# Will this change to a Trainium2 kernel pass its check?

The kernel runs 4 model parts in a row (deberta, fastc, griffin, zamba) on the 8 cores of one Trainium2 chip. It is written with Tile and Bass and kept as a source tree under src/, which a build step joins into one file. The check builds it, runs it in the instruction-level simulator with the race detector on, and compares the outputs with a reference. The source before the change passes.

## The change

~~~diff
--- a/src/common/fold.py
+++ b/src/common/fold.py
@@ -5,23 +5,26 @@
     diag = k.sb(name, [128, n, 128], BF)
     diagonals(k, diag[:], 128, col)
 def jobs(k, out, raw, diag, n_k):
-    def one(kt):
+    def one(kt, act_only=False):
         w, n = raw(), out.shape[2]
         ps = k.ps(BANKS[kt % 2], [128, 512], F32)
         for i, part in enumerate((kt, n_k + kt)):
             k.nc.tensor.matmul(ps[:, :n], lhsT=k[diag][:, part, :], rhs=w[:, part, :], start=i == 0, stop=i == 1)
-        if kt % 2:
+        if kt % 2 or act_only:
             k.nc.scalar.copy(out=out[:, kt, :], in_=ps[:, :n])
         else:
             k.nc.vector.tensor_copy(out=out[:, kt, :], in_=ps[:, :n])
-    return [lambda kt=kt: one(kt) for kt in range(n_k)]
+    return [lambda act_only=False, kt=kt: one(kt, act_only) for kt in range(n_k)]
 def narrow_job(k, out, raw, diag, n_k):
-    def all_tiles():
+    def all_tiles(act_only=False):
         w, n = raw(), out.shape[2]
         ps = k.ps(BANKS[0], [128, n_k, n], F32)
         for kt in range(n_k):
             for i, part in enumerate((kt, n_k + kt)):
                 k.nc.tensor.matmul(ps[:, kt, :], lhsT=k[diag][:, part, :], rhs=w[:, part, :], start=i == 0, stop=i == 1)
-        k.nc.vector.tensor_copy(out=out, in_=ps[:])
+        if act_only:
+            k.nc.scalar.copy(out=out, in_=ps[:])
+        else:
+            k.nc.vector.tensor_copy(out=out, in_=ps[:])
     return all_tiles
 
--- a/src/common/kit.py
+++ b/src/common/kit.py
@@ -24,9 +24,9 @@
         self.nc.scalar.activation(out=self.sb("spare", [128, 1], F32)[:], in_=self["neghalf"][:], func=func)
     def later(self, *jobs):
         self.jobs += jobs
-    def idle(self, count):
+    def idle(self, count, act_only=False):
         for _ in range(min(count, len(self.jobs))):
-            self.jobs.pop(0)()
+            self.jobs.pop(0)(act_only)
     def open(self, *roots, **dsts):
         if self.window:
             self.window.close()
--- a/src/common/norms.py
+++ b/src/common/norms.py
@@ -10,7 +10,8 @@
     nc.vector.tensor_scalar(out=r[:n], in0=var, scalar1=scale, scalar2=eps, op0=ALU.mult, op1=ALU.add)
     nc.gpsimd.tensor_tensor(out=r[:n], in0=r[:n], in1=k["neghalf"][:n], op=ALU.pow)
     return r[:n]
-def layer_stats(k, x, eps, parts=(), add=None, dummies=WARM):
+def layer_stats(k, x, eps, parts=(), add=None, dummies=WARM, jobs=0):
+    k.idle(jobs, True)
     warm.keep(k, WARM_BANK, dummies)
     n, width = x.shape
     st, mv = k.sb("ln_stats", [128, width // CHUNK, 6], F32), k.sb("ln_mv", [128, 2], F32)
--- a/src/fastc/tail.py
+++ b/src/fastc/tail.py
@@ -3,7 +3,7 @@
 from src.fastc.config import D, EPS, OWN
 def run(k):
     x4 = k["f_x4"]
-    mean, rstd = norms.layer_stats(k, x4[:], EPS)
+    mean, rstd = norms.layer_stats(k, x4[:], EPS, dummies=2, jobs=5)
     n, y1 = k.sb("f_n5", [OWN, D], F32), k.sb("y1", [OWN, D])
     norms.affine(k, y1[:], n[:], x4[:], mean, rstd, k["f_gout"][:], k["f_bout"][:])
 
--- a/src/griffin/inproj.py
+++ b/src/griffin/inproj.py
@@ -9,15 +9,15 @@
     channels.expect(k, root, h=k.sb("g_h", [128, KB // 2, 2 * 768])[:], rs=k.sb("g_rs", [1, 768], F32)[:], **more)
 def gather(k):
     nc, y1 = k.nc, k["y1"]
-    (y1T, parts), sq, ss = norms.pair_tile(k, "g_y1T", KB, OWN), k.sb("f_n5", [OWN, BLOCK], F32), k.sb("ln_mv", [128, 2], F32)
+    y1T, sq, ss = k.sb("g_y1T", [128, KB // 2, OWN, 2]), k.sb("f_n5", [OWN, BLOCK], F32), k.sb("ln_mv", [128, 2], F32)
     def evac(lo, ps):
-        for f in range(KB):
-            nc.vector.tensor_copy(out=parts[f], in_=ps[:, f, :])
-    norms.turn(k, Banks(k, [4]), y1[:], KB, evac)
-    k.window.post("h", y1T, repeat="R p k f -> S p k (R f)")
+        nc.vector.tensor_copy(out=y1T[:].rearrange("p k t j -> p k j t"), in_=ps[:].rearrange("p (k j) t -> p k j t", j=2))
+    norms.turn(k, Banks(k, [6]), y1[:], KB, evac)
+    k.window.post("h", y1T[:].rearrange("p k t j -> p k (t j)"), repeat="R p k f -> S p k (R f)")
     nc.scalar.activation(out=sq[:], in_=y1[:], func=AF.Square, accum_out=ss[:OWN, 0:1])
+    k.idle(3, True)
     rstd = norms.rstd_of(k, ss[:OWN, 0:1], OWN, EPS, 1.0 / BLOCK)
-    ps, row = k.ps(5, [128, OWN], F32), k.sb("g_row", [1, OWN], F32)
+    ps, row = k.ps(7, [128, OWN], F32), k.sb("g_row", [1, OWN], F32)
     nc.tensor.matmul(ps[:1], lhsT=rstd, rhs=k["ident32"][:OWN, :OWN], start=True, stop=True)
     nc.vector.tensor_copy(out=row[:], in_=ps[:1])
     k.window.post("rs", row[:], repeat="R p t -> S p (R t)")
--- a/src/schedule.py
+++ b/src/schedule.py
@@ -70,27 +70,27 @@
     f_conv.run(k)
     g_inputs.fold_weights(k)
     f_ffn.second(k, lambda: k.idle(4))
+    z_inputs.fold_weights(k)
     k.t["y1_part"] = export.rows(k, 1, 96, 512)
     g_inproj.expect(k, k["y1_part"], **z_inproj.destinations(k))
     f_tail.run(k)
 def griffin(k):
-    z_inputs.fold_weights(k)
     g_inproj.gather(k)
     g_inproj.prepare(k)
-    k.idle(8)
+    k.idle(9)
     g_inproj.spread(k)
     g_inproj.residual(k)
     parts = [g_inproj.project(k, half) for half in range(2)]
     k.window.deliver(k["y1"][:])
     k.table(AF.Exp)
-    k.idle(4)
+    k.idle(7)
     sums = [g_recurrent.gates(k, half, banks) for half, banks in enumerate(((0, 1, 2), (3, 6, 7)))]
     for half in range(2):
         g_recurrent.scan(k, half, sums[half], *parts[half])
-    k.idle(2)
+    warm.keep(k, 4, 16)
     for half in range(2):
         g_output.project(k, half)
-        k.idle(2)
+        warm.keep(k, 4, 6)
     export.store(k, 1, k["y1_part"])
     k.t["g_hiddens"] = hiddens = [g_mlp.Hidden(k, half, banks) for banks in [Banks(k, [0, 1, 2, 3])] for half in range(2)]
     hiddens[0].begin()
--- a/src/zamba/plan.py
+++ b/src/zamba/plan.py
@@ -8,7 +8,7 @@
 def spans():
     s = Span
     out = [
-        s("z_h", KB * ROW, "f.end", "z.ssd"), s("z_ss8", 2 * ROW, "f.end", "z.proj"), s("z_x", 2 * ROW, "z.proj", "z.out"), s("z_wf", KB * COLS * 2, "g.in", "z.ssd"), s("z_gains", 2 * KB * 256, "f.qkv", "z.ssd"),
+        s("z_h", KB * ROW, "f.end", "z.ssd"), s("z_ss8", 2 * ROW, "f.end", "z.proj"), s("z_x", 2 * ROW, "z.proj", "z.out"), s("z_wf", KB * COLS * 2, "f.end", "z.ssd"), s("z_gains", 2 * KB * 256, "f.qkv", "z.ssd"),
         s("z_diag", TAPS * TILES * 256, "f.qkv", "z.conv"), s("z_mask", 256, "d.end", "z.ssd"), s("z_sel", HEADS * 256, "d.end", "z.ssd"), s("z_run3", ROW, "d.end", "z.ssd"), s("z_dskip", HEADS * 256, "f.qkv", "z.ssd"), s("z_one", 4 * TOKENS, "d.end", "z.ssd"),
         s("z_negA", 4, "f.qkv", "z.ssd"), s("z_skip", 4 * HEADS, "f.qkv"), s("z_dtw", 2 * KB * HEADS * 2, "d.mlp", "z.in"), s("z_skip16", 2 * HEADS, "d.out", "f.qkv"),
         s("z_gz", 2 * HEADS * ROW, "z.conv", "z.ssd"), s("z_gzo", 2 * HEADS * ROW, "z.conv", "z.ssd"), s("z_t", 2 * ROW, "z.conv", copies=3), s("z_th", 2 * ROW, "z.conv", copies=3), s("z_rest", 2 * ROW, "z.conv"), s("z_mid", ROW, "z.conv"), s("z_u", TILES * (TOKENS + PAD + 1) * 2, "z.proj", "z.conv"),
~~~

## Review

The diff moves z_inputs.fold_weights ahead of the export rows and f_tail.run, and starts the span of z_wf at f.end. Starting from the hunk of src/schedule.py: in which order do the fold calls and idle calls run around f_ffn.second and griffin?

~~~text
$ cat -n src/schedule.py | sed -n '1,80p'
1	from contextlib import ExitStack
2	from src.common import consts, export, mlp, warm
3	from src.common.arena import Arena, Banks
4	from src.common.counts import CountSets
5	from src.common.kit import AF, Kit
6	from src.common.stream import Stream
7	from src.deberta import attention as d_attention
8	from src.deberta import inputs as d_inputs
9	from src.deberta import mlp as d_mlp
10	from src.deberta import output as d_output
11	from src.deberta import plan as d_plan
12	from src.deberta import qkv as d_qkv
13	from src.deberta.config import STAGES as D_STAGES
14	from src.fastc import attention as f_attention
15	from src.fastc import conv as f_conv
16	from src.fastc import ffn as f_ffn
17	from src.fastc import inputs as f_inputs
18	from src.fastc import output as f_output
19	from src.fastc import plan as f_plan
20	from src.fastc import qkv as f_qkv
21	from src.fastc import tail as f_tail
22	from src.fastc.config import STAGES as F_STAGES
23	from src.griffin import inproj as g_inproj
24	from src.griffin import inputs as g_inputs
25	from src.griffin import mlp as g_mlp
26	from src.griffin import output as g_output
27	from src.griffin import plan as g_plan
28	from src.griffin import recurrent as g_recurrent
29	from src.griffin.config import STAGES as G_STAGES
30	from src.zamba import inproj as z_inproj
31	from src.zamba import inputs as z_inputs
32	from src.zamba import output as z_output
33	from src.zamba import plan as z_plan
34	from src.zamba import ssd as z_ssd
35	from src.zamba.config import STAGES as Z_STAGES
36	STAGES = D_STAGES + F_STAGES + G_STAGES + Z_STAGES
37	def load_inputs(k):
38	    d_inputs.load(k)
39	    f_inputs.load(k)
40	def load_later_inputs(k):
41	    g_inputs.load(k)
42	    z_inputs.load(k)
43	def build_griffin(k):
44	    k["g_cols_"].build(k, 4)
45	    g_inputs.build(k)
46	def build_zamba(k):
47	    k["z_cols_"].build(k, 6)
48	    z_inputs.build(k)
49	def deberta(k):
50	    d_inputs.turn_x(k)
51	    d_qkv.first(k)
52	    d_attention.run(k, lambda: load_later_inputs(k))
53	    f_inputs.patterns(k)
54	    f_inputs.spread_tables(k)
55	    d_output.run(k)
56	    rest = d_mlp.run(k, lambda: z_inputs.load_steps(k), lambda: f_inputs.turn(k))
57	    z_inputs.patterns(k)
58	    return rest
59	def fastc(k, rest):
60	    y0 = export.rows(k, 0, 96, 768)
61	    f_qkv.expect(k, y0)
62	    def behind_norm():
63	        rest()
64	        f_inputs.build(k)
65	    f_ffn.first(k, lambda: build_griffin(k), behind_norm)
66	    f_qkv.run(k, lambda: build_zamba(k))
67	    f_attention.run(k)
68	    export.store(k, 0, y0)
69	    f_output.run(k)
70	    f_conv.run(k)
71	    g_inputs.fold_weights(k)
72	    f_ffn.second(k, lambda: k.idle(4))
73	    k.t["y1_part"] = export.rows(k, 1, 96, 512)
74	    g_inproj.expect(k, k["y1_part"], **z_inproj.destinations(k))
75	    f_tail.run(k)
76	def griffin(k):
77	    z_inputs.fold_weights(k)
78	    g_inproj.gather(k)
79	    g_inproj.prepare(k)
80	    k.idle(8)
~~~

The lines place z_inputs.fold_weights first in griffin, after f_tail.run at line 75; line 72 hands k.idle(4) to f_ffn.second, called after the Griffin folds are queued at line 71 and before the Zamba folds are. Following the fold_weights name in the diff: what does z_inputs.fold_weights allocate, queue and read?

~~~text
$ cat -n src/zamba/inputs.py | sed -n '1,75p'
1	from src.common.fold import gains, jobs, narrow_job
2	from src.common.kit import AF, ALU, F32
3	from src.common.taps import diagonals
4	from src.common.stream import Bundle
5	from src.zamba.config import CH, COLS, HEADS, KB, STATE, TAPS, TILES, TOKENS
6	from src.zamba.plan import columns
7	from src.zamba.ssd import ROWS
8	FAR = -1.0e30
9	def load(k):
10	    k.t["z_cols_"] = cols = columns(k)
11	    small = Bundle(k, "z_small")
12	    cols.load(k, small)
13	    small.dma_start(out=k.sb("z_skip16", [128, HEADS])[:], in_=k.ins["zamba_skip"].partition_broadcast(128))
14	    small.start()
15	def load_steps(k):
16	    tiny = Bundle(k, "z_tiny", k.nc.gpsimd)
17	    tiny.dma_start(out=k.sb("z_dtw", [128, 2 * KB, HEADS])[:], in_=k.ins["zamba_w_dt"].rearrange("(k p) n -> p k n", p=128))
18	    tiny.start()
19	def patterns(k):
20	    nc = k.nc
21	    mask = k.sb("z_mask", [128, 128])
22	    nc.gpsimd.memset(mask[:], 0.0)
23	    nc.gpsimd.affine_select(out=mask[:], in_=mask[:], pattern=[[1, 128]], compare_op=ALU.is_ge, fill=FAR, base=0, channel_multiplier=-1)
24	    sel = k.sb("z_sel", [ROWS, HEADS, 128])
25	    nc.gpsimd.memset(sel[:], 0.0)
26	    for q in range(0, ROWS, 32):
27	        nc.gpsimd.tensor_copy(out=sel[q : q + HEADS], in_=k["ident"][:HEADS, :HEADS].unsqueeze(2).broadcast_to([HEADS, HEADS, 128]))
28	    nc.gpsimd.memset(k.sb("z_run3", [ROWS, TOKENS])[:], 0.0)
29	    nc.gpsimd.memset(k.sb("z_one", [HEADS, TOKENS], F32)[:], 1.0)
30	def build(k):
31	    nc, cols = k.nc, k["z_cols_"]
32	    nc.vector.tensor_copy(out=k.sb("z_skip", [128, HEADS], F32)[:], in_=k["z_skip16"][:])
33	    diagonals(k, k.sb("z_dskip", [128, HEADS, 128])[:], 128, lambda h: k["z_skip"][:, h : h + 1])
34	    gains(k, "z_gains", 2 * KB, lambda i: cols.at("g_a", i))
35	    diag = k.sb("z_diag", [128, TILES, TAPS, 128])
36	    for i in range(TILES):
37	        diagonals(k, diag[:, i], 128, lambda j: cols.at(f"taps{i}", j))
38	    neg = k.sb("z_negA", [HEADS, 1], F32)
39	    nc.scalar.activation(out=neg[:], in_=cols.at("a_log"), func=AF.Exp)
40	    nc.vector.tensor_scalar(out=neg[:], in0=neg[:], scalar1=-1.0, scalar2=None, op0=ALU.mult)
41	def fold_weights(k):
42	    wf = k.sb("z_wf", [128, KB, COLS])
43	    def part(at, n):
44	        return wf[:, :, at : at + n]
45	    k.later(*jobs(k, part(CH, CH), lambda: k.stream.get("z_v"), "z_gains", KB))
46	    k.later(*jobs(k, part(2 * CH, 2 * STATE), lambda: k.stream.get("z_pg"), "z_gains", KB))
47	    k.later(narrow_job(k, part(2 * CH + 2 * STATE, HEADS), lambda: k["z_dtw"], "z_gains", KB))
48	    k.later(*jobs(k, part(0, CH), lambda: k.stream.get("z_z"), "z_gains", KB))
~~~

Lines 45 to 48 show jobs that read stream entries z_v, z_pg, z_z and the tile z_dtw, and fill z_wf from k.sb at line 42. From those calls: which stream entries, idle calls and later calls exist in src, and in which files?

~~~text
$ grep -rnE 'stream\.|\.idle\(|\.later\(|\bSTAGES =|\.free_at|layer_stats\(|def get|fold_weights|BANKS =|WARM_BANK =|WARM =' src
src/griffin/config.py:10:STAGES = ["g.in", "g.proj", "g.gate", "g.scan", "g.out", "g.mlp", "g.down", "g.end"]
src/griffin/output.py:6:    every, nc, cols, w, here = k[f"g_t{half}"], k.nc, k["g_cols_"], k.stream.get("g_wo"), slice(half * HALF, (half + 1) * HALF)
src/griffin/inputs.py:29:def fold_weights(k):
src/griffin/inputs.py:31:    k.later(*jobs(k, wf, lambda: k.stream.get("g_yu"), "g_gains", KB))
src/griffin/mlp.py:14:        accumulate(k.nc, ps[:], [(k.stream.get("g_gu")[:, f, at : at + 128], k[f"g_hall{self.half}"][:, f, :]) for f in range(KD)])
src/griffin/mlp.py:39:        k, w, hid, part = self.k, self.k.stream.get("g_down"), self.hid, self.k.sb("g_part", [128, KD, HALF])
src/griffin/recurrent.py:7:    w, every, out = k.stream.get("g_ri"), k[f"g_u{half}"], []
src/deberta/config.py:10:STAGES = ["d.in", "d.qkv", "d.attn", "d.out", "d.mlp", "d.end"]
src/deberta/output.py:7:    nc, w = k.nc, k.stream.get("d_wo")
src/deberta/output.py:17:    mean, rstd = norms.layer_stats(k, y[:], EPS, parts, k["d_xown"][:])
src/deberta/inputs.py:22:    k.stream.advance("d.in", count=1, queue=nc.scalar)
src/deberta/inputs.py:34:    k.stream.advance("d.in")
src/deberta/mlp.py:10:        return k.stream.get(f"d_up{c // 2}")[:, kt, c % 2 * CHUNK : (c % 2 + 1) * CHUNK]
src/deberta/mlp.py:11:    block = Block("d_up", up, [k.stream.get(f"d_up{i}") for i in range(3)], lambda m: k.stream.get(f"d_down{m // 8}")[:, m % 8, :], KD, KF, AF.Gelu_apprx_tanh, k["d_bups"], (k["d_ba"], k["d_bdown"]))
src/deberta/mlp.py:13:    k.stream.advance("d.end")
src/deberta/mlp.py:16:    mean, rstd = norms.layer_stats(k, y[:], EPS, parts, k["d_x1"][:], 0)
src/deberta/attention.py:29:    tiles = [k[n] for n in ("d_k0", "d_k1", "d_q0", "d_q1", "d_va", "d_xT", "d_xq")] + [*k["d_bands"], out, *banks, k.stream.get("d_qkv"), k["d_cols"]]
src/deberta/attention.py:32:    k.stream.advance("d.out", k["d_mixr"][0:1, 0, 0, 0:16], 3)
src/deberta/attention.py:34:    k.stream.advance("d.out")
src/deberta/qkv.py:8:    (at, n), w = PARTS[i], k.stream.get("d_qkv")
src/deberta/qkv.py:11:    (at, n), w = PARTS[i], k.stream.get("d_qkv")
src/deberta/qkv.py:36:    va, w = k.sb("d_va", [128, 6, WID]), k.stream.get("d_qkv")
src/schedule.py:36:STAGES = D_STAGES + F_STAGES + G_STAGES + Z_STAGES
src/schedule.py:71:    g_inputs.fold_weights(k)
src/schedule.py:72:    f_ffn.second(k, lambda: k.idle(4))
src/schedule.py:77:    z_inputs.fold_weights(k)
src/schedule.py:80:    k.idle(8)
src/schedule.py:86:    k.idle(4)
src/schedule.py:90:    k.idle(2)
src/schedule.py:93:        k.idle(2)
src/schedule.py:103:    k.idle(len(k.jobs))
src/schedule.py:110:            k.stream.advance("z.proj", k["z_h"][0:1, 0, 0:16])
src/common/arena.py:5:BANKS = 8
src/common/stream.py:39:    def get(self, name):
src/common/fold.py:3:BANKS = (4, 5)
src/common/norms.py:5:WARM_BANK, WARM = 3, 9
src/common/norms.py:13:def layer_stats(k, x, eps, parts=(), add=None, dummies=WARM):
src/fastc/config.py:6:STAGES = ["f.ffn1", "f.qkv", "f.attn", "f.out", "f.conv", "f.ffn2", "f.end"]
src/fastc/output.py:5:    parts, w, got = pieces(k, (0,), WIN, D), k.stream.get("f_wo"), k["f_mixr"]
src/fastc/tail.py:6:    mean, rstd = norms.layer_stats(k, x4[:], EPS)
(60 lines in all)
~~~

The grep named src/common/arena.py for the bank count, src/common/norms.py:5 with warm bank 3, and src/common/fold.py:3 with banks 4 and 5, but printed 40 of 60 lines, so stream users may be missing from it. Following k.sb and k.ps in the diff: how does src/common/arena.py place tiles?

~~~text
$ cat -n src/common/arena.py | sed -n '1,80p'
1	import random
2	from concourse import bass
3	SBUF_BYTES = 192 * 1024
4	BANK_BYTES = 2048
5	BANKS = 8
6	ALIGN = 32
7	TRIES = 400
8	class Span:
9	    def __init__(self, name, nbytes, first, last=None, copies=1):
10	        self.name, self.first, self.last, self.copies = name, first, last or first, copies
11	        self.nbytes = -(-nbytes // ALIGN) * ALIGN
12	def lay_out(spans, stages):
13	    at = {s: i for i, s in enumerate(stages)}
14	    named = {}
15	    for s in spans:
16	        one = named.setdefault(s.name, (s.nbytes, s.copies, []))
17	        assert one[:2] == (s.nbytes, s.copies) and at[s.first] <= at[s.last], s.name
18	        one[2].append((at[s.first], at[s.last]))
19	    def size(item):
20	        return item[1][0] * item[1][1]
21	    def life(item):
22	        return sum(b - a + 1 for a, b in item[1][2])
23	    seed = random.Random(1)
24	    for _ in range(TRIES):
25	        by_size, by_life, noise = seed.uniform(0.5, 2.5), seed.uniform(0, 3), seed.uniform(0, 1)
26	        order = sorted(named.items(), key=lambda x: -(size(x) ** by_size) * life(x) ** by_life * seed.uniform(1 - noise / 2, 1 + noise))
27	        plan, peak = place(order)
28	        if peak <= SBUF_BYTES:
29	            return plan
30	    use = [sum(size(item) for item in named.items() if any(a <= i <= b for a, b in item[1][2])) // 1024 for i in range(len(stages))]
31	    raise AssertionError(f"no plan fits: KB used by stage are {dict(zip(stages, use))}")
32	def place(items):
33	    placed, plan = [], {}
34	    for name, (nbytes, copies, lives) in items:
35	        size = nbytes * copies
36	        busy = sorted((o, o + n) for o, n, other in placed if any(x <= b and a <= y for a, b in lives for x, y in other))
37	        off = 0
38	        for lo, hi in busy:
39	            if off + size <= lo:
40	                break
41	            off = max(off, hi)
42	        placed.append((off, size, lives))
43	        plan[name] = (off, nbytes, copies)
44	    return plan, max(o + n for o, n, _ in placed)
45	class Arena:
46	    def __init__(self, tc, stack, spans, stages):
47	        self.plan = lay_out(spans, stages)
48	        self.turn = {}
49	        self.sbuf = stack.enter_context(tc.tile_pool(name="arena", bufs=1))
50	        self.psum = stack.enter_context(tc.tile_pool(name="banks", bufs=1, space=bass.MemoryType.PSUM))
51	    def sb(self, name, shape, dtype):
52	        off, nbytes, copies = self.plan[name]
53	        i = self.turn.get(name, 0)
54	        self.turn[name] = i + 1
55	        return self.sbuf.tile(shape, dtype, name=f"{name}_{i}", tag=f"{name}_{i}", offset=off + nbytes * (i % copies))
56	    def ps(self, bank, shape, dtype):
57	        i = self.turn["bank"] = self.turn.get("bank", 0) + 1
58	        return self.psum.tile(shape, dtype, name=f"ps{i}", tag=f"ps{i}", offset=bank * BANK_BYTES)
59	class Banks:
60	    def __init__(self, kit, banks, width=1):
61	        self.kit, self.banks, self.width, self.i = kit, banks, width, 0
62	    def take(self, shape, dtype):
63	        bank = self.banks[self.i % len(self.banks)]
64	        self.i += 1
65	        return self.kit.ps(bank, shape, dtype)
~~~

Following the stream.get lines of src/zamba/inputs.py: how does src/common/stream.py place its entries, at which stages does it load and release them, and does get demand an order?

~~~text
$ cat -n src/common/stream.py | sed -n '1,80p'
1	from src.common.arena import Span
2	from src.common.kit import BF
3	SEMAPHORES = 16
4	PIECE_BYTES = 2048
5	DMA_DONE = 16
6	class Load:
7	    def __init__(self, name, shape, pieces, when, until):
8	        self.name, self.shape, self.when, self.until, self.nbytes = name, shape, when, until, 2
9	        for d in shape[1:]:
10	            self.nbytes *= d
11	        self.pieces = [p for piece in pieces for p in split(*piece)]
12	    def span(self):
13	        return Span("w_" + self.name, self.nbytes, self.when, self.until)
14	def split(where, src):
15	    tiles = src.shape[1]
16	    step = max(1, PIECE_BYTES // (2 * src.shape[2]))
17	    first = where[1].start or 0
18	    for lo in range(0, tiles, step):
19	        hi = min(tiles, lo + step)
20	        yield (where[0], slice(first + lo, first + hi), *where[2:]), src[:, lo:hi, :]
21	class Stream:
22	    def __init__(self, kit, loads):
23	        self.kit, self.loads, self.tiles, self.turn = kit, list(loads), {}, 0
24	        self.sems = [kit.tc.alloc_semaphore(f"ring{i}") for i in range(SEMAPHORES)]
25	    def advance(self, stage, after=None, count=99, queue=None):
26	        if after is not None:
27	            tick = self.kit.sb("tick", [1, 16], after.dtype)
28	            self.kit.nc.sync.dma_start(out=tick[:, : after.shape[-1]], in_=after)
29	        while self.loads and self.loads[0].when == stage and count:
30	            self.start(self.loads.pop(0), queue or self.kit.nc.sync)
31	            count -= 1
32	    def start(self, load, queue):
33	        k, sem = self.kit, self.sems[self.turn % SEMAPHORES]
34	        self.turn += 1
35	        tile = self.tiles[load.name] = k.sb("w_" + load.name, load.shape, BF)
36	        with k.tc.tile_critical(name="load_" + load.name, done={(sem, DMA_DONE * len(load.pieces)): [tile]}):
37	            for where, src in load.pieces:
38	                queue.dma_start(out=tile[where], in_=src).then_inc(sem, DMA_DONE)
39	    def get(self, name):
40	        return self.tiles[name]
41	class Bundle:
42	    def __init__(self, kit, name, queue=None):
43	        self.kit, self.name, self.queue, self.moves = kit, name, queue or kit.nc.sync, []
44	    def dma_start(self, *, out, in_):
45	        self.moves.append((out, in_))
46	    def start(self):
47	        tc = self.kit.tc
48	        sem = tc.alloc_semaphore(self.name)
49	        tiles = [self.kit.owner[n] for n in dict.fromkeys(out.tensor.name for out, _ in self.moves)]
50	        with tc.tile_critical(name=self.name, done={(sem, DMA_DONE * len(self.moves)): tiles}):
51	            for out, in_ in self.moves:
52	                self.queue.dma_start(out=out, in_=in_).then_inc(sem, DMA_DONE)
~~~

src/common/arena.py:33-44 guarantees two spans separate bytes where their stage ranges meet, and lets them share bytes otherwise; src/common/stream.py:29-36 allocates a load when its stage is advanced, and get at line 40 looks up the tile of a load already started, in any order. The diff moves z_wf in src/zamba/plan.py: from which stage to which do z_v, z_pg, z_z and z_dtw live?

~~~text
$ cat -n src/zamba/plan.py | sed -n '1,50p'
1	from src.common import rms
2	from src.common.arena import Span
3	from src.common.columns import Columns, row, rows_of
4	from src.common.kit import ds
5	from src.common.stream import Load
6	from src.zamba.config import CH, COLS, D, HEADS, INNER, KB, PAD, STATE, TAPS, TILES, TOKENS
7	ROW = TOKENS * 2
8	def spans():
9	    s = Span
10	    out = [
11	        s("z_h", KB * ROW, "f.end", "z.ssd"), s("z_ss8", 2 * ROW, "f.end", "z.proj"), s("z_x", 2 * ROW, "z.proj", "z.out"), s("z_wf", KB * COLS * 2, "g.in", "z.ssd"), s("z_gains", 2 * KB * 256, "f.qkv", "z.ssd"),
12	        s("z_diag", TAPS * TILES * 256, "f.qkv", "z.conv"), s("z_mask", 256, "d.end", "z.ssd"), s("z_sel", HEADS * 256, "d.end", "z.ssd"), s("z_run3", ROW, "d.end", "z.ssd"), s("z_dskip", HEADS * 256, "f.qkv", "z.ssd"), s("z_one", 4 * TOKENS, "d.end", "z.ssd"),
13	        s("z_negA", 4, "f.qkv", "z.ssd"), s("z_skip", 4 * HEADS, "f.qkv"), s("z_dtw", 2 * KB * HEADS * 2, "d.mlp", "z.in"), s("z_skip16", 2 * HEADS, "d.out", "f.qkv"),
14	        s("z_gz", 2 * HEADS * ROW, "z.conv", "z.ssd"), s("z_gzo", 2 * HEADS * ROW, "z.conv", "z.ssd"), s("z_t", 2 * ROW, "z.conv", copies=3), s("z_th", 2 * ROW, "z.conv", copies=3), s("z_rest", 2 * ROW, "z.conv"), s("z_mid", ROW, "z.conv"), s("z_u", TILES * (TOKENS + PAD + 1) * 2, "z.proj", "z.conv"),
15	        s("z_uc", TILES * ROW, "z.conv", "z.ssd"), s("z_dt", 2 * ROW, "z.proj", "z.ssd", copies=4), s("z_run", 64, "z.conv", "z.ssd"),
16	        s("z_G", 384 * 2, "z.conv", "z.ssd"), s("z_fade", HEADS * 384 * 2, "z.conv", "z.ssd"), s("z_link", HEADS * 384 * 2, "z.conv", "z.ssd"),
17	        s("z_vd", 2 * HEADS * 256, "z.conv", "z.ssd"), s("z_mg", HEADS * 512, "z.ssd", copies=2), s("z_mo", HEADS * 256, "z.ssd", "z.out", copies=2),
18	        s("z_part", 8 * ROW, "z.out", copies=2), s("z_got", 8 * ROW, "z.proj", "z.end", copies=2), s("z_xrows", 2 * ROW, "z.ssd", "z.end"), s("y3", ROW, "z.out", "z.end", copies=2), s("y3_all", 2 * D, "g.end", "z.end", copies=2), s("zo_ss8", ROW, "z.proj", "z.end", copies=2),
19	    ]
20	    out += Columns.spans("z_cols", 16 + TAPS * TILES + HEADS + 2, "d.out", "f.qkv", "z.end")
21	    return out + rms.spans("z", TOKENS, "g.end", "z.ssd") + rms.spans("zo", TOKENS // 2, "z.ssd", "z.end", wide=HEADS, sums=2)
22	def columns(k):
23	    def v(name):
24	        return k.ins["zamba_" + name]
25	    group = (k.rank("sync") // 4) * STATE
26	    at = [k.rank("sync") * CH + i * 128 for i in range(HEADS)] + [group + INNER, group + INNER + 2 * STATE]
27	    entries = [("g_a", rows_of(v("g_a")))] + [(f"taps{i}", [(0, v("taps")[:, ds(c, 128)])]) for i, c in enumerate(at)]
28	    return Columns("z_cols", entries + [("g_o", rows_of(v("g_o"))), ("dt_bias", row(v("dt_bias"))), ("a_log", row(v("a_log")))])
29	def loads(k):
30	    every = slice(None)
31	    def tiles(name):
32	        return k.ins["zamba_" + name].rearrange("(k p) n -> p k n", p=128)
33	    z, u, group = tiles("w_z"), tiles("w_u"), (k.rank("sync") // 4) * STATE
34	    pg = [((every, every, slice(i * STATE, (i + 1) * STATE)), u[:, :, ds(group + INNER + 2 * i * STATE, STATE)]) for i in range(2)]
35	    out = [
36	        Load("z_v", [128, 2 * KB, CH], [((every,) * 3, u[:, :, ds(k.rank("sync") * CH, CH)])], "f.out", "z.in"),
37	        Load("z_z", [128, 2 * KB, CH], [((every,) * 3, z)], "f.out", "z.ssd"),
38	        Load("z_pg", [128, 2 * KB, 2 * STATE], pg, "f.out", "z.in"),
39	    ]
40	    return out + [Load("z_wo", [128, HEADS, D], [((every,) * 3, tiles("w_o"))], "z.proj", "z.out")]
~~~

The earlier list stopped at 40 of 60 lines, so most stream users in src/fastc and any in src/zamba did not show. Following f.end in the diff's z_wf span and k.idle in src/schedule.py:72: which fastc lines name f.ffn2 or f.end, advance the stream, run idle, or take banks?

~~~text
$ grep -rnE 'f\.ffn2|f\.end|stream\.|idle|behind|Banks\(|\.ps\(|layer_stats|k\.t\[' src/fastc
src/fastc/config.py:6:STAGES = ["f.ffn1", "f.qkv", "f.attn", "f.out", "f.conv", "f.ffn2", "f.end"]
src/fastc/output.py:5:    parts, w, got = pieces(k, (0,), WIN, D), k.stream.get("f_wo"), k["f_mixr"]
src/fastc/tail.py:6:    mean, rstd = norms.layer_stats(k, x4[:], EPS)
src/fastc/inputs.py:8:    k.t["f_cols_"] = cols = columns(ins)
src/fastc/inputs.py:12:        k.t[f"f_bups{i}"] = vectors.lay_long(k, f"f_bup{i}", ins[f"fastc_b_f{i}up"], FF // 4, small)
src/fastc/inputs.py:15:        k.t["f_" + name] = one = k.sb("f_cs", [128, 6, 32])
src/fastc/inputs.py:42:        k.t["f_" + name + "4"] = four
src/fastc/inputs.py:48:        ps = k.ps(2 + i, [128, 768], BF)
src/fastc/plan.py:11:        s("f_n", D * 2, "f.ffn1", "f.end", copies=2), s("f_hT", KD * WIN * 2, "f.ffn1", "f.end", copies=2),
src/fastc/plan.py:12:        s("f_bup1", FF // 4 * 2, "d.in", "f.ffn1"), s("f_bup2", FF // 4 * 2, "d.in", "f.ffn2"), s("f_hid1", KF * OWN * 2, "f.ffn1"), s("f_hid2", KF * OWN * 2, "f.ffn2"),
src/fastc/plan.py:20:        s("f_x2", D * 4, "f.out", "f.ffn2"), s("f_sig", KD * WIN * 4, "f.conv"), s("f_uT", KD * WIN * 2, "f.conv"),
src/fastc/plan.py:21:        s("f_sT", KD * OWN * 2, "f.conv"), s("f_cv", D * 4, "f.conv"), s("f_x3", D * 4, "f.conv", "f.end"),
src/fastc/plan.py:22:        s("f_x4", D * 4, "f.end"), s("f_n5", D * 4, "f.end", copies=2), s("y1", D * 2, "f.end", "g.scan"),
src/fastc/plan.py:24:    out += vectors.spans("f", {n: D for n in GAINS} | {"rows1": len(ROWS) * D}, "d.in", "f.end")
src/fastc/plan.py:25:    out += Columns.spans("f_cols", 87, "d.in", "d.end", "f.end")
src/fastc/plan.py:26:    return out + softmax.spans("f.attn", "f.attn", 384) + norms.spans("f.ffn1", "f.end")
src/fastc/plan.py:57:    return ffn(1, "d.out", "f.ffn1") + mid + ffn(2, "f.qkv", "f.ffn2")
src/fastc/conv.py:7:    nc, cols, w = k.nc, k["f_cols_"], k.stream.get("f_pw1")
src/fastc/conv.py:9:    mean, rstd = norms.layer_stats(k, k["f_x2"][:], EPS)
src/fastc/conv.py:11:    norms.turn_affine(k, Banks(k, [4, 5]), n[:], hT, lambda f: cols.at("g_c", f), lambda f: cols.at("b_c", f), order=k["f_perm"][:])
src/fastc/conv.py:22:    wide(k, Banks(k, [2, 3, 6, 7]), 2 * KD, WIN, weight, lambda kt: hT[:, kt, :], KD, evac)
src/fastc/conv.py:29:    ps = k.ps(0, [128, D], F32)
src/fastc/conv.py:33:    mean, rstd = norms.layer_stats(k, ps[:OWN], EPS)
src/fastc/conv.py:38:    norms.turn(k, Banks(k, [4, 5]), n[:], KD, silu)
src/fastc/conv.py:39:    w = k.stream.get("f_pw2")
src/fastc/attention.py:9:    nc, banks = k.nc, [k.ps(bank, [128, 512], F32) for bank in (6, 7)]
src/fastc/attention.py:21:    tiles = [k[n] for n in ("f_kT", "f_va", "f_hall", "f_cols")] + [*k["f_qTs"], out, *banks, k.stream.get("f_qkv")]
src/fastc/attention.py:28:    k.stream.advance("f.out", k["f_mixr"][0:1, 0, 0:16])
src/fastc/ffn.py:10:    mean, rstd = norms.layer_stats(k, x, EPS)
src/fastc/ffn.py:12:    norms.turn_affine(k, Banks(k, [4, 5]), n[:], hT, lambda f: cols.at(f"g_f{i}", f), lambda f: cols.at(f"b_f{i}", f))
src/fastc/ffn.py:17:        return k.stream.get(f"f_up{i}{c // 2}")[:, kt, c % 2 * CHUNK : (c % 2 + 1) * CHUNK]
src/fastc/ffn.py:18:    body = Block(f"f_up{i}", up, [k.stream.get(f"f_up{i}{c}") for c in range(2)], lambda m: k.stream.get(f"f_dn{i}{m // 8}")[:, m % 8, :], KD, KF, AF.Silu, k[f"f_bups{i}"], (row,))
src/fastc/qkv.py:10:    k.t["f_edges"] = every = k.nc.dram_tensor("f_edges", [64, D], F32)
src/fastc/qkv.py:15:    mean, rstd = norms.layer_stats(k, x1[:OWN], EPS)
src/fastc/qkv.py:17:    norms.turn_affine(k, Banks(k, [4, 5]), n[:], parts, lambda f: cols.at("g_a", f), lambda f: cols.at("b_a", f))
src/fastc/qkv.py:30:    k.t["f_qTs"] = [k.sb("f_qT", [128, HALF]) for _ in range(2)]
src/fastc/qkv.py:34:    nc, w, cols = k.nc, k.stream.get("f_qkv"), k["f_cols_"]
src/fastc/qkv.py:35:    banks = Banks(k, [0, 1, 2, 3])
src/fastc/qkv.py:48:    va, w = k.sb("f_va", [128, 6, HD]), k.stream.get("f_qkv")
src/fastc/qkv.py:57:    k.stream.advance("f.qkv", k["f_hall"][0:1, 0, 0:16])
~~~

The hunk of src/griffin/inproj.py changes the y1T tile, its rearranged post and the banks: which writers, readers and destination shapes do expect, gather, prepare, spread and project hold, and which banks do they take?

~~~text
$ cat -n src/griffin/inproj.py | sed -n '1,75p'
1	from src.common import norms
2	from src.common.arena import Banks
3	from src.common.kit import AF, ALU, F32, ds
4	from src.common.matmul import accumulate
5	from src.common.taps import convolve
6	from src.griffin import channels
7	from src.griffin.config import BLOCK, EPS, EXT, HALF, KB, MAIN, OWN, PAD, TOKENS
8	def expect(k, root, **more):
9	    channels.expect(k, root, h=k.sb("g_h", [128, KB // 2, 2 * 768])[:], rs=k.sb("g_rs", [1, 768], F32)[:], **more)
10	def gather(k):
11	    nc, y1 = k.nc, k["y1"]
12	    (y1T, parts), sq, ss = norms.pair_tile(k, "g_y1T", KB, OWN), k.sb("f_n5", [OWN, BLOCK], F32), k.sb("ln_mv", [128, 2], F32)
13	    def evac(lo, ps):
14	        for f in range(KB):
15	            nc.vector.tensor_copy(out=parts[f], in_=ps[:, f, :])
16	    norms.turn(k, Banks(k, [4]), y1[:], KB, evac)
17	    k.window.post("h", y1T, repeat="R p k f -> S p k (R f)")
18	    nc.scalar.activation(out=sq[:], in_=y1[:], func=AF.Square, accum_out=ss[:OWN, 0:1])
19	    rstd = norms.rstd_of(k, ss[:OWN, 0:1], OWN, EPS, 1.0 / BLOCK)
20	    ps, row = k.ps(5, [128, OWN], F32), k.sb("g_row", [1, OWN], F32)
21	    nc.tensor.matmul(ps[:1], lhsT=rstd, rhs=k["ident32"][:OWN, :OWN], start=True, stop=True)
22	    nc.vector.tensor_copy(out=row[:], in_=ps[:1])
23	    k.window.post("rs", row[:], repeat="R p t -> S p (R t)")
24	def spread(k):
25	    ps, rb = k.ps(6, [128, TOKENS], F32), k.sb("g_rin", [128, TOKENS], F32)
26	    k.nc.tensor.matmul(ps[:], lhsT=k["ones32"][:1], rhs=k["g_rs"][:, :TOKENS], start=True, stop=True)
27	    k.nc.scalar.copy(out=rb[:], in_=ps[:])
28	def prepare(k):
29	    k.t["g_us"] = [k.sb("g_u", [128, TOKENS + PAD]) for _ in range(2)]
30	    cols = k["g_cols_"]
31	    for t, n, bias in ((k["g_us"][0], MAIN, cols.at("b_u")), (k["g_us"][1], EXT, cols.at("yu_e", part=slice(EXT, 2 * EXT)))):
32	        k.nc.vector.tensor_scalar(out=t[:n, :PAD], in0=bias.broadcast_to([n, PAD]), scalar1=-1.0, scalar2=None, op0=ALU.mult)
33	def residual(k):
34	    f = k.rank("gpsimd") % 4
35	    own = k["g_h"][:].rearrange("p k (t j) -> p k t j", j=2)[:, ds(f // 2, 1), :TOKENS, ds(f % 2, 1)]
36	    k.nc.gpsimd.tensor_copy(out=k.sb("g_x", [128, TOKENS])[:], in_=own)
37	def project(k, half):
38	    nc, cols, wf, h, u, cb = k.nc, k["g_cols_"], k["g_wf"], k["g_h"], k["g_us"], k["g_cb"]
39	    banks, first = Banks(k, [0, 1, 2, 3]), half * HALF
40	    rb = k["g_rin"][:, first : first + HALF]
41	    def product(at, n):
42	        ps = banks.take([128, HALF], F32)
43	        accumulate(nc, ps[:n], [(wf[:, f, at : at + n], norms.pair_part(h, f, first, HALF)) for f in range(KB)])
44	        return ps
45	    here = slice(PAD + first, PAD + first + HALF)
46	    side, uc = ([k.sb(name, [128, HALF]) for _ in range(2)] for name in ("g_side", "g_uc"))
47	    pu = product(MAIN, MAIN)
48	    nc.vector.tensor_tensor(out=u[0][:, here], in0=pu[:], in1=rb, op=ALU.mult)
49	    pe = product(2 * MAIN, 2 * EXT)
50	    nc.vector.tensor_tensor(out=u[1][:EXT, here], in0=pe[EXT : 2 * EXT], in1=rb[EXT : 2 * EXT], op=ALU.mult)
51	    py = product(0, MAIN)
52	    conv = Banks(k, [4, 5])
53	    for i, (diag, n, post) in enumerate((("g_diag", MAIN, channels.post_main), ("g_diag_e", EXT, channels.post_extra))):
54	        ps = conv.take([128, HALF], F32)
55	        convolve(k, ps[:n], k[diag][:], u[i][:n, first : first + HALF + PAD], HALF)
56	        nc.vector.tensor_scalar(out=uc[i][:n], in0=ps[:n], scalar1=cb[:n, i : i + 1], scalar2=None, op0=ALU.add)
57	        post(k, "u", half, uc[i])
58	    for i, (ps, n, bias) in enumerate(((py, MAIN, cols.at("b_y")), (pe, EXT, cols.at("yu_e", part=slice(0, EXT))))):
59	        t = k.sb("g_ty", [128, HALF], F32)
60	        nc.vector.tensor_tensor(out=t[:n], in0=ps[:n], in1=rb[:n], op=ALU.mult)
61	        nc.scalar.activation(out=side[i][:n], in_=t[:n], func=AF.Gelu_apprx_tanh, bias=bias, scale=1.0)
62	    return uc, side
~~~

src/zamba/plan.py:36-38 loads z_v, z_z and z_pg from f.out to z.in or z.ssd, and z_dtw lives to z.in; src/fastc/plan.py:22 ends f_n5 at f.end though gather allocates it later. Followed from y1T, g_h and g_row there: where do the griffin spans start and end?

~~~text
$ cat -n src/griffin/plan.py | sed -n '1,60p'
1	from src.common import rms
2	from src.common.arena import Span
3	from src.common.columns import Columns, row, rows_of
4	from src.common.kit import ds
5	from src.common.stream import Load
6	from src.griffin.config import CH, D, HALF, HID, KB, KD, KR, MAIN, MH, OWN, PAD, PART, TAPS, TOKENS
7	ROW = TOKENS * 2
8	HROW = HALF * 2
9	def spans():
10	    s = Span
11	    out = [
12	        s("g_y1T", KB * OWN * 2, "g.in"), s("g_row", OWN * 4, "g.in"), s("g_rs", 768 * 4, "f.end", "g.proj"), s("g_rin", 2 * ROW, "g.proj"), s("g_ty", 2 * HROW, "g.proj", copies=2),
13	        s("g_h", KB * 768 * 2, "f.end", "g.proj"), s("g_x", ROW, "g.proj", "g.out"), s("g_cb", 8, "f.ffn1", "g.proj"), s("g_bt", 4, "f.ffn1"),
14	        s("g_wf", KB * 2 * CH * 2, "f.ffn2", "g.proj"), s("g_gains", 2 * KB * 256, "f.ffn1", "f.ffn2"), s("g_diag", TAPS * 256, "f.ffn1", "g.proj"), s("g_diag_e", TAPS * 64, "f.ffn1", "g.proj"),
15	        s("g_hc", 8, "f.ffn1", "g.scan"), s("g_hb", 16, "f.ffn1", "g.scan"),
16	        s("g_side", HROW, "g.proj", "g.scan", copies=4), s("g_u", (TOKENS + PAD) * 2, "g.in", "g.proj", copies=2), s("g_uc", HROW, "g.proj", "g.scan", copies=4),
17	        s("g_uall", KR * HROW, "f.end", "g.gate", copies=2), s("g_ts", HROW, "g.scan", "g.out", copies=4), s("g_tall", KR * HROW, "f.end", "g.out", copies=2),
18	        s("g_x1", 2 * ROW, "g.out", "z.out"), s("g_x1g", HROW, "g.out", "g.mlp", copies=2), s("g_hall", KD * HROW, "f.end", "g.end", copies=2),
19	        s("g_ss8", 2 * HROW, "f.end", "g.end", copies=2), s("g_got", KD * HROW, "f.end", "z.conv", copies=2),
20	        s("g_t", 2 * HROW, "g.mlp", "g.end", copies=2), s("g_gl", 2 * HROW, "g.mlp", "g.end", copies=2),
21	        s("g_hid", MH * HROW, "g.mlp", "z.in", copies=2), s("g_part", KD * HROW, "g.down", "z.in", copies=2), s("g_y", 2 * HROW, "g.end", "z.conv", copies=2), s("y2T", ROW, "g.end", "z.out"), s("g_rows", ROW, "z.proj", "z.out"),
22	    ]
23	    out += [s("g_" + n, 2 * HROW, "g.gate", "g.scan", copies=2) for n in ("thr", "thi", "keep", "q", "iu")] + [s("g_trail", 2 * HROW, "g.gate", "g.scan", copies=4)]
24	    out += Columns.spans("g_cols", 26, "d.out", "f.ffn1", "g.end")
25	    return out + rms.spans("g", HALF, "g.out", "z.conv", 2)
26	def runs(k):
27	    r = k.rank("sync")
28	    return (r * MAIN, MAIN), (r * PART + 8 * MAIN, PART), (r * PART + 9 * MAIN, PART)
29	def columns(k):
30	    main, *extra = runs(k)
31	    def v(name, run=None):
32	        ap = k.ins["griffin_" + name]
33	        return ap if run is None else ap[ds(*run)]
34	    def taps(run):
35	        return v("taps")[:, ds(*run)]
36	    entries = [("g_a", rows_of(v("g_a"))), ("taps", [(0, taps(main))]), ("taps_e", [(i * PART, taps(e)) for i, e in enumerate(extra)])]
37	    entries += [(n, row(v(n, main))) for n in ("b_y", "b_u", "b_r", "b_i", "rate")] + [(n, row(v(n))) for n in ("b_o", "g_m")]
38	    entries += [(n + m + "_e", row(*(v("b_" + x, e) for x in (n, m) for e in extra))) for n, m in ("yu", "ri")]
39	    return Columns("g_cols", entries + [("rate_e", row(*(v("rate", e) for e in extra)))])
40	def loads(k):
41	    every = slice(None)
42	    main, *extra = runs(k)
43	    def tiles(name):
44	        return k.ins["griffin_" + name].rearrange("(k p) n -> p k n", p=128)
45	    def whole(name, shape, src, when, until):
46	        return Load(name, shape, [((every,) * 3, src)], when, until)
47	    def channels(first, second):
48	        out, at = [], 0
49	        for name, run in ((first, main), (second, main), *((n, e) for n in (first, second) for e in extra)):
50	            out.append(((every, every, slice(at, at + run[1])), tiles(name)[:, :, ds(*run)]))
51	            at += run[1]
52	        return out
53	    gu = [((every, every, slice(i * HID, (i + 1) * HID)), tiles(n)) for i, n in enumerate(("w_mgate", "w_mup"))]
54	    return [
55	        Load("g_yu", [128, KD, 2 * CH], channels("w_y", "w_u"), "f.qkv", "f.ffn2"), Load("g_ri", [128, KR, 2 * CH], channels("w_r", "w_i"), "f.qkv", "g.gate"),
56	        whole("g_wo", [128, KR, 128], tiles("w_o"), "f.out", "g.out"), Load("g_gu", [128, KD, 2 * HID], gu, "f.out", "g.end"),
57	        whole("g_down", [128, MH, D], tiles("w_mdown"), "f.out", "z.in"),
58	    ]
~~~

Following norms.turn, pair_tile, rstd_of and layer_stats in the diff: does turn call evac once over all of KB, what strides does pair_tile give, and which ln spans and warm tiles are used?

~~~text
$ cat -n src/common/norms.py | sed -n '1,80p'
1	from src.common import warm
2	from src.common.arena import Span
3	from src.common.kit import AF, ALU, F32
4	CHUNK = 256
5	WARM_BANK, WARM = 3, 9
6	def spans(first, last):
7	    return [Span("ln_stats", 24 * 3, first, last, copies=2), Span("ln_mv", 8, first, last, copies=2), Span("ln_rstd", 4, first, last, copies=2)]
8	def rstd_of(k, var, n, eps, scale=1.0):
9	    nc, r = k.nc, k.sb("ln_rstd", [128, 1], F32)
10	    nc.vector.tensor_scalar(out=r[:n], in0=var, scalar1=scale, scalar2=eps, op0=ALU.mult, op1=ALU.add)
11	    nc.gpsimd.tensor_tensor(out=r[:n], in0=r[:n], in1=k["neghalf"][:n], op=ALU.pow)
12	    return r[:n]
13	def layer_stats(k, x, eps, parts=(), add=None, dummies=WARM):
14	    warm.keep(k, WARM_BANK, dummies)
15	    n, width = x.shape
16	    st, mv = k.sb("ln_stats", [128, width // CHUNK, 6], F32), k.sb("ln_mv", [128, 2], F32)
17	    for lo, ps in parts or ((0, x),):
18	        hi = lo + ps.shape[1]
19	        if parts:
20	            k.nc.vector.tensor_tensor(out=x[:, lo:hi], in0=ps, in1=add[:, lo:hi], op=ALU.add)
21	        for at in range(lo, hi, CHUNK):
22	            k.nc.vector.bn_stats(out=st[:n, at // CHUNK, :], in_=x[:, at : at + CHUNK])
23	    k.nc.vector.bn_aggr(out=mv[:n], in_=st[:n].rearrange("p a b -> p (a b)"))
24	    return mv[:n, 0:1], rstd_of(k, mv[:n, 1:2], n, eps)
25	def normalize(k, out, x, mean, rstd):
26	    k.nc.vector.tensor_scalar(out=out, in0=x, scalar1=mean, scalar2=rstd, op0=ALU.subtract, op1=ALU.mult)
27	def affine(k, out, between, x, mean, rstd, gain, bias):
28	    k.nc.vector.scalar_tensor_tensor(out=between, in0=x, scalar=mean, in1=gain, op0=ALU.subtract, op1=ALU.mult)
29	    k.nc.vector.scalar_tensor_tensor(out=out, in0=between, scalar=rstd, in1=bias, op0=ALU.mult, op1=ALU.add)
30	def turn(k, banks, src, tiles, evac, order=None, groups=1):
31	    n = src.shape[0]
32	    perm = k["ident"][:n, :n] if order is None else order
33	    step, out = -(-tiles // groups), []
34	    for lo in range(0, tiles, step):
35	        hi = min(tiles, lo + step)
36	        ps = banks.take([128, hi - lo, n], src.dtype)
37	        for i in range(lo, hi):
38	            k.nc.tensor.transpose(ps[:, i - lo, :], src[:, i * 128 : (i + 1) * 128], perm)
39	        out.append((lo, ps))
40	    for lo, ps in out:
41	        evac(lo, ps)
42	def pair_tile(k, name, tiles, n):
43	    tile = k.sb(name, [128, tiles // 2, n, 2])
44	    return tile[:].rearrange("p k t j -> p k (t j)"), [tile[:, f // 2, :, f % 2] for f in range(tiles)]
45	def pair_part(tile, f, first, n):
46	    return tile[:, f // 2, :].rearrange("p (t j) -> p t j", j=2)[:, first : first + n, f % 2]
47	def turn_affine(k, banks, src, out, gain, bias, order=None):
48	    outs = out if isinstance(out, list) else [out[:, i, :] for i in range(out.shape[1])]
49	    def evac(lo, ps):
50	        for j in range(ps.shape[1]):
51	            i = lo + j
52	            if lo == 0:
53	                k.nc.vector.tensor_scalar(out=outs[i], in0=ps[:, j, :], scalar1=gain(i), scalar2=bias(i), op0=ALU.mult, op1=ALU.add)
54	            else:
55	                k.nc.scalar.activation(out=outs[i], in_=ps[:, j, :], func=AF.Identity, bias=bias(i), scale=gain(i))
56	    turn(k, banks, src, len(outs), evac, order, 2)
~~~

Following f_ffn.second in the hunk of src/schedule.py: which tiles does it still use while z_wf now starts at f.end?

~~~text
$ cat -n src/fastc/ffn.py | sed -n '1,45p'
1	from src.common import norms
2	from src.common.arena import Banks
3	from src.common.kit import AF, ALU, F32
4	from src.common.matmul import pieces
5	from src.common.mlp import CHUNK, Block, feed_forward
6	from src.fastc.config import D, EPS, KD, KF, OWN
7	def block(k, i, x, row, out, between, meanwhile=None):
8	    nc, cols = k.nc, k["f_cols_"]
9	    n, hT, hid = k.sb("f_n", [OWN, D]), k.sb("f_hT", [128, KD, OWN]), k.sb(f"f_hid{i}", [128, KF, OWN])
10	    mean, rstd = norms.layer_stats(k, x, EPS)
11	    norms.normalize(k, n[:], x, mean, rstd)
12	    norms.turn_affine(k, Banks(k, [4, 5]), n[:], hT, lambda f: cols.at(f"g_f{i}", f), lambda f: cols.at(f"b_f{i}", f))
13	    if meanwhile:
14	        meanwhile()
15	    parts = pieces(k, (0,), OWN, D)
16	    def up(kt, c):
17	        return k.stream.get(f"f_up{i}{c // 2}")[:, kt, c % 2 * CHUNK : (c % 2 + 1) * CHUNK]
18	    body = Block(f"f_up{i}", up, [k.stream.get(f"f_up{i}{c}") for c in range(2)], lambda m: k.stream.get(f"f_dn{i}{m // 8}")[:, m % 8, :], KD, KF, AF.Silu, k[f"f_bups{i}"], (row,))
19	    feed_forward(k, body, parts, hT, hid, (1, 2, 3), (6, 7), between)
20	    nc.vector.scalar_tensor_tensor(out=out, in0=parts[0][1], scalar=0.5, in1=x, op0=ALU.mult, op1=ALU.add)
21	def first(k, between, meanwhile):
22	    block(k, 1, k["y0"][:, :D], k["f_bf1"], k.sb("f_x1", [128, D], F32)[:OWN], between, meanwhile)
23	def second(k, between):
24	    block(k, 2, k["f_x3"][:], k["f_bf2"], k.sb("f_x4", [OWN, D], F32)[:], between)
~~~

The rows show f_x4 allocated at src/fastc/ffn.py:24 while its span is f.end, g_gains and g_yu ending at f.ffn2, and turn calling evac once for one group. Following those spans and src/schedule.py:72: how large is KB, OWN and D, how often does the callback run, and what does warm.keep take?

~~~text
$ grep -rnE '(^|, )(KB|KD|OWN|D|BLOCK|COLS|CH|HEADS|KF)\b.* = |between\(|between:|def keep|self\.jobs|def feed_forward|warm\.keep|k\.ps\(bank|Banks\(k, \[4|matmul\(ps\[:, :n\]' src
src/griffin/config.py:1:TOKENS, D, BLOCK, WIDTH, FF = 512, 1024, 512, 1280, 3072
src/griffin/config.py:2:OWN = 96
src/griffin/config.py:4:CH, MAIN, EXT, PART = 160, 128, 32, 16
src/griffin/config.py:5:KB, KR, KD = BLOCK // 128, WIDTH // 128, D // 128
src/griffin/inproj.py:16:    norms.turn(k, Banks(k, [4]), y1[:], KB, evac)
src/griffin/inproj.py:52:    conv = Banks(k, [4, 5])
src/griffin/recurrent.py:9:        ps = k.ps(bank, [128, HALF], F32)
src/deberta/config.py:1:TOKENS, D, FF, HEADS, HD = 768, 768, 3072, 12, 64
src/deberta/config.py:2:OWN = 96
src/deberta/config.py:6:KD, KF = D // 128, FF // 128
src/deberta/output.py:21:    norms.turn_affine(k, Banks(k, [4, 5]), n[:], hT, lambda i: cols.at("ga", i), lambda i: cols.at("ba", i))
src/deberta/inputs.py:38:    banks = Banks(k, [4, 5, 6, 7])
src/deberta/inputs.py:43:        warm.keep(k, 3, 3)
src/deberta/attention.py:10:    out, banks = k.sb("d_mix", [128, 2, 2, Q]), [k.ps(bank, [128, 512], F32) for bank in (6, 7)]
src/deberta/attention.py:37:        warm.keep(k, 1, 4)
src/deberta/qkv.py:23:    banks = Banks(k, [4, 5, 6])
src/common/warm.py:8:def keep(k, bank, count):
src/common/warm.py:9:    on(k, k.ps(bank, [128, N], F32)[:], count)
src/common/kit.py:11:        self.ranks, self.jobs = {}, []
src/common/kit.py:26:        self.jobs += jobs
src/common/kit.py:28:        for _ in range(min(count, len(self.jobs))):
src/common/kit.py:29:            self.jobs.pop(0)()
src/common/mlp.py:14:def feed_forward(k, b, parts, hT, hid, wide, turned, between=None):
src/common/mlp.py:16:    if between:
src/common/mlp.py:17:        between()
src/common/rms.py:14:    ps, row = k.ps(bank, [128, n], F32), k.sb(f"{prefix}_ss", [1, n], F32)
src/common/rms.py:21:    ps, r = k.ps(bank, [128, tiles], F32), k.sb(f"{prefix}_rms", [128, tiles], F32)
src/common/rms.py:29:    ps, rb = k.ps(bank, [128, tiles * 128], F32), k.sb(f"{prefix}_rb", [128, tiles * 128], F32)
src/common/vectors.py:10:        ps = k.ps(banks[lo // 512 % len(banks)], [128, 512], F32)
src/common/columns.py:25:        turned = k.ps(bank, [128, self.n], BF)
src/common/fold.py:12:            k.nc.tensor.matmul(ps[:, :n], lhsT=k[diag][:, part, :], rhs=w[:, part, :], start=i == 0, stop=i == 1)
src/common/matmul.py:15:    return [(lo, k.ps(bank, [128, min(BANK, width - lo)], F32)[:n]) for bank, lo in zip(banks, range(0, width, BANK))]
src/common/softmax.py:22:        self.k, self.nc, self.units, self.jobs, self.counts = k, k.nc, units, jobs, k.counts.take()
src/common/softmax.py:35:                if token in self.jobs:
src/common/softmax.py:36:                    self.multiply(token, self.jobs[token])
src/common/softmax.py:37:                elif token.upper() in self.jobs and token != token.upper():
src/common/softmax.py:38:                    self.take_out(token, self.jobs[token.upper()])
src/common/pipeline.py:7:    ps = [k.ps(bank, [128, n], F32) for bank in banks]
src/common/norms.py:14:    warm.keep(k, WARM_BANK, dummies)
src/fastc/config.py:1:TOKENS, D, FF, HEADS, HD = 768, 512, 2048, 8, 64
(60 lines in all)
~~~

src/griffin/config.py:1 and 5 give BLOCK 512 and KB 4, src/common/mlp.py:16-17 shows one callback call, and src/common/warm.py:8-9 shows keep taking a fresh PSUM tile; the bodies of the window and of Tile's overlap rule were not read. With the span of z_wf moved together with its allocation, what does the check report?

## Verdict

1. The change allocates z_wf before f_tail.run, runs Zamba folds inside the tail and gather, sends their copies to the scalar engine, and moves gather's PSUM tiles to banks 6 and 7.
2. Memory: f_x4 is allocated at src/fastc/ffn.py:24 and read by the tail. Its span is f.end (src/fastc/plan.py:22). z_wf now also starts at f.end, so src/common/arena.py:36 separates their bytes. Had it stayed at g.in, they could have overlapped. f_n5, y1, g_h and g_rs are separated likewise.
3. Inputs: z_v, z_z and z_pg load at f.out, z_gains lives from f.qkv, and z_dtw lives to z.in. All are present.
4. Queue: four Griffin jobs run in f_ffn.second, before g_gains and g_yu end at f.ffn2. The Zamba jobs number 3 KB + 1 with Zamba's own KB, whose value was not printed; kit.idle caps the count.
5. Banks: jobs use 4 and 5, layer_stats warms 3, gather uses 6 and 7. Each k.ps makes a new tile, so reuse is likely ordered by Tile; its rule was not read.
6. Layout: f equals 2k+j in the new evacuation, matching pair_tile and pair_part.
7. Open: the new span reshuffles the offsets. f_x4 is allocated during f.ffn2, and f_n5 after g_y1T, outside their spans, so either could meet a live tile. Whether a plan fits at f.end was not computed. This weighs most, and it likely holds.

Forecast: passes.

## The check

~~~text
tile_stack_deberta_fastc_griffin_zamba.py: 50 modules, 1981 lines
Relative error of output 0 in the simulator: 3.490e-03
Relative error of output 1 in the simulator: 4.746e-03
Relative error of output 2 in the simulator: 7.046e-03
Relative error of output 3 in the simulator: 8.130e-03
1 passed
~~~

## What the pass rests on

The check passed with four relative errors from 3.490e-03 to 8.130e-03, so the open layout question came out well, though a pass names no reason. From src/common/arena.py:36 and the z_wf span: does the kernel still build and run when z_wf is allocated before the tail but planned only from g.in?

The span of z_wf from f.end guards the tail. z_wf is now allocated after f_ffn.second and written by jobs inside the tail, while f_x4 is still read and f_n5 and y1 are allocated later. Planned from g.in, z_wf may take bytes of such f.end tiles. If it does, Tile should find tile slots that wait for each other: a tile allocated after z_wf needs its release, whose last reader comes in Zamba, behind that tile; the build likely reports a deadlock.

~~~diff
--- a/src/zamba/plan.py
+++ b/src/zamba/plan.py
@@ -8,7 +8,7 @@
 def spans():
     s = Span
     out = [
-        s("z_h", KB * ROW, "f.end", "z.ssd"), s("z_ss8", 2 * ROW, "f.end", "z.proj"), s("z_x", 2 * ROW, "z.proj", "z.out"), s("z_wf", KB * COLS * 2, "f.end", "z.ssd"), s("z_gains", 2 * KB * 256, "f.qkv", "z.ssd"),
+        s("z_h", KB * ROW, "f.end", "z.ssd"), s("z_ss8", 2 * ROW, "f.end", "z.proj"), s("z_x", 2 * ROW, "z.proj", "z.out"), s("z_wf", KB * COLS * 2, "g.in", "z.ssd"), s("z_gains", 2 * KB * 256, "f.qkv", "z.ssd"),
         s("z_diag", TAPS * TILES * 256, "f.qkv", "z.conv"), s("z_mask", 256, "d.end", "z.ssd"), s("z_sel", HEADS * 256, "d.end", "z.ssd"), s("z_run3", ROW, "d.end", "z.ssd"), s("z_dskip", HEADS * 256, "f.qkv", "z.ssd"), s("z_one", 4 * TOKENS, "d.end", "z.ssd"),
         s("z_negA", 4, "f.qkv", "z.ssd"), s("z_skip", 4 * HEADS, "f.qkv"), s("z_dtw", 2 * KB * HEADS * 2, "d.mlp", "z.in"), s("z_skip16", 2 * HEADS, "d.out", "f.qkv"),
         s("z_gz", 2 * HEADS * ROW, "z.conv", "z.ssd"), s("z_gzo", 2 * HEADS * ROW, "z.conv", "z.ssd"), s("z_t", 2 * ROW, "z.conv", copies=3), s("z_th", 2 * ROW, "z.conv", copies=3), s("z_rest", 2 * ROW, "z.conv"), s("z_mid", ROW, "z.conv"), s("z_u", TILES * (TOKENS + PAD + 1) * 2, "z.proj", "z.conv"),
~~~

Tile's scheduler likely reports core 0 deadlocked at the build, waiting for a tile slot, with z_wf and a tile of f.end in the same bytes. No core should run.

~~~text
tile_stack_deberta_fastc_griffin_zamba.py: 50 modules, 1981 lines
E   concourse.bass_interp.DeadlockException: Deadlock detected!
E   Tile z_wf_0_2861 (needed by I-2881, InstTensorCopy from src/common/fold.py:14) is waiting for a slot of tag 'z_wf_0' (without tag= or offset=, a tile's tag is its name) of pool 'arena' (bufs=1); live tiles on the bytes of that tag's free slots: f_x4_0_2721.
E   Tile ps107_2886 (needed by I-2887, InstMatmult from src/common/fold.py:12) is waiting for a slot of tag 'ps107' (without tag= or offset=, a tile's tag is its name) of pool 'banks' (bufs=1); live tiles on the bytes of that tag's free slots: ps105_2878.
E   If tiles on the same bytes must be live at the same time, give one of them other bytes, for example with offset= or a larger ring window.
Core 0 deadlocked waiting for tile slot z_wf_0_2861 (space=SB, bytes=2629632, tag=Some("z_wf_0_arena_97")) in I-2881
Core 0 deadlocked waiting for tile slot ps107_2886 (space=PSUM, bytes=262144, tag=Some("ps107_banks_100")) in I-2887
(cores stuck: [0]; every core's waits and its program are in check.log)
1 failed
~~~

## Why

The changed kernel passes with z_wf allocated before f_tail.run. In src/zamba/plan.py its span now starts at f.end, the span of f_x4 in src/fastc/plan.py, and src/common/arena.py:36 keeps spans that share a stage on separate bytes. In the tail, fold jobs run at the start of layer_stats, ahead of its reads of f_x4. With only that start put back to g.in, the build deadlocked: z_wf, needed by the copy at src/common/fold.py:14, waited for bytes that held the live f_x4. The runs do not isolate the new banks, the scalar-engine copies or the job counts. To carry away: z_wf passed with a g.in start and its folds queued after f_tail.run, and with an f.end start and folds queued before it, while a g.in start with folds queued before it failed on the bytes of f_x4.

Read before the verdict: src/schedule.py:1-80, src/zamba/inputs.py:1-75, src/common/arena.py:1-80, src/common/stream.py:1-80, src/zamba/plan.py:1-50, src/griffin/inproj.py:1-75, src/griffin/plan.py:1-60, src/common/norms.py:1-80, src/fastc/ffn.py:1-45.
